# Will this change to a Trainium2 kernel pass its check?

The kernel runs 4 model parts in a row (eva02, gmlpl, whispd, pythia410) on the 8 cores of one Trainium2 chip. It is written with Tile and Bass and kept as a source tree under src/, which a build step joins into one file. The check builds it, runs it in the instruction-level simulator with the race detector on, and compares the outputs with a reference. The source before the change passes.

## The change

~~~diff
--- a/src/common/constants.py
+++ b/src/common/constants.py
@@ -10,9 +10,9 @@
         self.power = zone.take("power", [128, 1], F32)
         self.ones = zone.take("ones_row", [1, 128], BF16)
         self.prime = zone.take("prime", [1, 1], F32)
-        self.many = zone.take("ones_rows", [32, 128], BF16)
-        self.even = zone.take("even", [32, 16], BF16)
-        self.odd = zone.take("odd", [1, 16], BF16)
+        self.many = zone.take("ones_rows", [48, 128], BF16)
+        self.even = zone.take("even", [48, 16], BF16)
+        self.odd = zone.take("odd", [48, 16], BF16)
         nc.gpsimd.memset(self.ident32[:], 1.0)
         nc.gpsimd.affine_select(out=self.ident32[:], in_=self.ident32[:], pattern=[[-1, 128]], compare_op=Alu.is_equal, fill=0.0, base=0, channel_multiplier=1)
         nc.vector.tensor_copy(self.ident[:], self.ident32[:])
--- a/src/common/own.py
+++ b/src/common/own.py
@@ -18,7 +18,7 @@
 def add_rows(env, s, k, ps, land, n, a, picks=None):
     for b in range(n):
         for h in range(2):
-            mm = env.nc.tensor.matmul(ps[h], lhsT=picks[:, b, :] if picks else pick(k, n, b, a), rhs=land[:, b, ps.cols(h)], start=False, stop=b == n - 1)
+            mm = env.nc.tensor.matmul(ps[h], lhsT=picks[:, b, :] if picks is not None else pick(k, n, b, a), rhs=land[:, b, ps.cols(h)], start=False, stop=b == n - 1)
     return [s.pe(mm)] * 2
 def sum_rows(env, s, k, ps, land, n, a, seeds):
     seed_rows(env, s, ps, seeds)
--- a/src/eva02/ffn.py
+++ b/src/eva02/ffn.py
@@ -1,8 +1,6 @@
 from concourse.mybir import AluOpType as Alu
 from concourse.mybir import ActivationFunctionType as Act
-from src.common import shared_stats
 from src.common.section import wait
-from src.common.warm import BANK, prime
 from src.eva02 import config as c
 class Gate:
     def __init__(self, env, s, p, k, w, pair_of, free=None):
@@ -50,29 +48,6 @@
         return self.statistics(i, self.product(i, silu))
     def activate(self, i):
         return self.multiply(i, self.silu(i))
-class LastSlot:
-    def __init__(self, env, p, k, w, pair):
-        self.env, self.p, self.k, self.w, self.pair, self.i = env, p, k, w, pair, w.n - 1
-    def start(self, s):
-        self.gate = Gate(self.env, s, self.p, self.k, self.w, {self.i: self.pair})
-        self.gate.biases()
-        for kt in range(c.KT):
-            self.gate.block(kt)
-        prime(self.env, s, self.k, Act.Silu)
-        s.keep([self.gate.done[self.i], self.gate.silu(self.i)], self.env.arena.pairs[self.pair])
-    def multiply(self, s):
-        self.gate.s = s
-        self.made = self.gate.multiply(self.i, None)
-        return self.made
-    def turn_out(self, s):
-        t = s.used[BANK] = shared_stats.turn_out(self.env, s, self.k, self.w.hst, self.w.st_rows, BANK, self.made, s.used.get(BANK))
-        s.keep(t, *self.env.arena.homes([BANK]))
-def normalize(env, s, w, mv_ready):
-    wait(env.nc.vector, mv_ready)
-    for i in range(w.n):
-        t = s.dve(env.nc.vector.tensor_scalar(out=w.hid[:, i, :], in0=w.hid[:, i, :], scalar1=w.mv[:, i, 0:1], scalar2=w.mv[:, i, 1:2], op0=Alu.subtract, op1=Alu.mult))
-    s.keep(t, w.mv, w.hid)
-    return t
 def turn_hidden(env, s, p, k, w, i, bank, ready, on_act):
     nc, cols = env.nc, slice(i * 128, (i + 1) * 128)
     ps = env.arena.bank16(bank, c.FFK * 128, c.FFW).rearrange("p (j n) -> p j n", j=c.FFK)
--- a/src/eva02/own.py
+++ b/src/eva02/own.py
@@ -33,27 +33,28 @@
 def low(env, s, w):
     t = s.pool(env.nc.gpsimd.tensor_tensor(out=w.xo[:], in0=w.x1[:], in1=high(w.x1), op=Alu.subtract))
     s.keep(t, w.x1, w.xo)
-def scale(env, s, p, k, w, bank):
-    nc, n = env.nc, w.own
-    mean, r, shift = (w.mv[:, i:i + 1] for i in range(3))
-    t = power(env, s, r, c.EPS, k.power[:n], s.dve(nc.vector.bn_aggr(out=w.mv[:, 0:2], in_=w.st_own[:])))
+def scale(env, s, p, k, w, bank, slots):
+    nc, rows = env.nc, slice(16 * slots.start, 16 * slots.stop)
+    n = rows.stop - rows.start
+    mean, r, shift = (w.mv[rows, i:i + 1] for i in range(3))
+    t = power(env, s, r, c.EPS, k.power[rows], s.dve(nc.vector.bn_aggr(out=w.mv[rows, 0:2], in_=w.st_own[rows])))
     s.keep(t, w.st_own, k.power)
     wait(nc.vector, t)
-    s.dve(nc.vector.tensor_scalar(out=w.diag[:, 0, :], in0=k.ident[:n, :n], scalar1=r, scalar2=None, op0=Alu.mult))
+    s.dve(nc.vector.tensor_scalar(out=w.diag[rows, 0, :n], in0=k.ident[rows, rows], scalar1=r, scalar2=None, op0=Alu.mult))
     wait(nc.vector, s.dve(nc.vector.tensor_scalar(out=shift, in0=mean, scalar1=r, scalar2=-1.0, op0=Alu.mult, op1=Alu.mult)))
-    t = s.dve(nc.vector.tensor_scalar(out=w.diag[:, 1, :], in0=k.ident[:n, :n], scalar1=shift, scalar2=None, op0=Alu.mult))
+    t = s.dve(nc.vector.tensor_scalar(out=w.diag[rows, 1, :n], in0=k.ident[rows, rows], scalar1=shift, scalar2=None, op0=Alu.mult))
     s.keep(t, w.mv)
-    rows, lin = env.arena.bank(bank, n), env.arena.bank(bank, 64 + n, 16)[:, 64:]
+    spread, lin = env.arena.bank(bank, n), env.arena.bank(bank, 64 + n, 16)[:, 64:]
     wait(nc.tensor, t, s.used.get(bank))
-    nc.tensor.matmul(rows, lhsT=k.many[:n, :], rhs=w.diag[:, 0, :], start=True, stop=True)
-    nc.tensor.matmul(lin, lhsT=k.even[:n, :], rhs=w.diag[:, 1, :], start=True, stop=False)
-    t = s.pe(nc.tensor.matmul(lin, lhsT=k.odd[:], rhs=k.ones[:, :n], start=False, stop=True))
-    s.keep(t, w.diag, k.many, k.even, k.odd, k.ones)
+    nc.tensor.matmul(spread, lhsT=k.many[rows, :], rhs=w.diag[rows, 0, :n], start=True, stop=True)
+    nc.tensor.matmul(lin, lhsT=k.even[rows, :], rhs=w.diag[rows, 1, :n], start=True, stop=False)
+    t = s.pe(nc.tensor.matmul(lin, lhsT=k.odd[rows, :], rhs=k.ident[rows, rows], start=False, stop=True))
+    s.keep(t, w.diag, k.many, k.even, k.odd, k.ident)
     wait(nc.vector, t)
-    for b in range(w.n):
-        s.dve(nc.vector.tensor_tensor(out=w.pick[:, b, :], in0=pick(k, w.n, b), in1=rows, op=Alu.mult))
-    t = s.used[bank] = s.dve(nc.vector.tensor_copy(w.lin[:], lin))
-    s.keep(t, w.pick, w.lin, k.picks[16][0], *env.arena.homes([bank]))
+    for i, b in enumerate(slots):
+        s.dve(nc.vector.tensor_tensor(out=w.pick[:, b, :n], in0=pick(k, len(slots), i), in1=spread, op=Alu.mult))
+    t = s.used[bank] = s.dve(nc.vector.tensor_copy(w.lin[:, rows], lin))
+    s.keep(t, w.pick, w.lin, k.ident, k.picks[16][0], *env.arena.homes([bank]))
 def gain_and_bias(env, s, p, k, banks, free):
     nc, a = env.nc, env.arena
     wait(nc.vector, free)
@@ -72,17 +73,15 @@
     s.keep(u, p.gbrow)
 def seed_ffn(env, s, p, k, w, pair, whole):
     eye = k.ident[:32, :32]
-    seeds = [(k.ones[:, :32], p.brow[1])]
+    seeds = [(k.ones[:, :32], p.brow[1]), (w.lin[:, :32], p.gb)] + [(eye, high(w.x1)), (eye, w.xo)] * whole
+    t = seed_rows(env, s, Halves(env.arena, pair, 32, 512), seeds)
+    s.keep(t, p.brow[1], w.lin, p.gb, k.ones, env.arena.pairs[pair])
     if whole:
-        seeds += [(eye, high(w.x1)), (eye, w.xo), (w.lin[:], p.gb)]
-    t = seed_rows(env, s, Halves(env.arena, pair, 32, 512), seeds)
-    s.keep(t, p.brow[1], k.ones, env.arena.pairs[pair])
-    if whole:
-        s.keep(t, w.x1, w.xo, w.lin, p.gb, k.ident)
+        s.keep(t, w.x1, w.xo, k.ident)
 def sum_ffn(env, s, k, w, pair):
-    ps, picks = Halves(env.arena, pair, 32, 512), getattr(w, "pick", None)
-    ticks = add_rows(env, s, k, ps, w.land, 2, 16, picks)
-    s.keep(ticks[-1], w.land, picks or k.picks[16][0])
+    ps = Halves(env.arena, pair, 32, 512)
+    ticks = add_rows(env, s, k, ps, w.land, 2, 16, w.pick)
+    s.keep(ticks[-1], w.land, w.pick)
     return ps, ticks
 def add_residual(env, s, w, ps, ticks, rows=slice(0, 32)):
     for h in range(2):
@@ -92,9 +91,9 @@
     return t
 def rest(env, s, p, k, w, pair):
     ps = Halves(env.arena, pair, 16, 512)
-    seed_rows(env, s, ps, [(k.ones[:, :16], p.brow[1])])
-    ticks = add_rows(env, s, k, ps, w.land[:, 2:3, :], 1, 16)
-    s.keep(ticks[-1], w.land, k.picks[16][0], p.brow[1], k.ones)
+    seed_rows(env, s, ps, [(k.ones[:, :16], p.brow[1]), (w.lin[:, 32:48], p.gb)])
+    ticks = add_rows(env, s, k, ps, w.land[:, 2:3, :], 1, 16, w.pick[:, 2:3, :16])
+    s.keep(ticks[-1], w.land, w.pick, w.lin, p.gb, p.brow[1], k.ones)
     add_residual(env, s, w, ps, ticks, slice(32, 48))
 def copy_out(env, s, w, ps, ready, pair):
     for h in range(2):
--- a/src/eva02/pieces.py
+++ b/src/eva02/pieces.py
@@ -1,28 +1,56 @@
+from concourse.mybir import AluOpType as Alu
 from concourse.mybir import ActivationFunctionType as Act
 from src.common.section import wait
 from src.eva02 import config as c
 class Pieces:
     def __init__(self, env, p, k, w):
-        self.env, self.nc, self.p, self.k, self.w = env, env.nc, p, k, w
+        self.env, self.nc, self.p, self.k, self.w, self.last = env, env.nc, p, k, w, w.n - 1
     def down(self, fill):
         for j in range(c.FFK):
-            fill.add(lambda s, bank, j=j: self.turn_hidden(s, bank, j))
-        for i in range(self.w.n - 1):
+            fill.add(lambda s, bank, j=j: self.turn_hidden(s, bank, (j,), range(self.last)))
+        for i in range(self.last):
             for h in range(2):
                 fill.add(lambda s, bank, i=i, h=h: self.down_half(s, bank, i, h), needs=i + h == 0)
     def rest(self, fill):
+        for g in range(2):
+            fill.add(lambda s, bank, g=g: self.gate_half(s, bank, g))
+        fill.add(lambda s, bank: self.turn_hidden(s, bank, range(c.FFK), (self.last,)), needs=True)
         for h in range(2):
-            fill.add(lambda s, bank, h=h: self.down_half(s, bank, self.w.n - 1, h))
-    def turn_hidden(self, s, bank, j):
-        nc, p, w = self.nc, self.p, self.w
-        ps = self.env.arena.bank16(bank, w.n * 128, c.FFW)
-        for i in range(w.n):
-            tr = nc.tensor.transpose(ps[:, i * 128:(i + 1) * 128], w.hid[:, i, j * c.FFW:(j + 1) * c.FFW], self.k.ident[:])
+            fill.add(lambda s, bank, h=h: self.down_half(s, bank, self.last, h), needs=h == 0)
+    def gate_half(self, s, bank, g):
+        nc, p, w, i = self.nc, self.p, self.w, self.last
+        ps = self.env.arena.bank(bank, c.FF)
+        nc.tensor.matmul(ps, lhsT=self.k.ones[:], rhs=p.bgu[:, g, :], start=True, stop=False)
+        for kt in range(c.KT):
+            mm = nc.tensor.matmul(ps, lhsT=w.ht[:, kt, i * 128:(i + 1) * 128], rhs=p.wgu[:, kt, g, :], start=False, stop=kt == c.KT - 1)
+        t = s.pe(mm)
+        s.keep(t, w.ht, p.wgu, p.bgu, self.k.ones)
+        yield
+        silu = p.silu[0]
+        if g == 0:
+            wait(nc.scalar, t)
+            u = self.made = s.act(nc.scalar.activation(out=silu[:], in_=ps, func=Act.Silu))
+            self.section = s
+            s.keep(u, silu)
+            return u
+        wait(nc.vector, t, self.made if s is self.section else None)
+        u = s.dve(nc.vector.tensor_tensor(out=w.hid[:, i, :], in0=ps, in1=silu[:], op=Alu.mult))
+        wait(nc.vector, u)
+        v = s.dve(nc.vector.bn_stats(out=w.hst[:, i, :], in_=w.hid[:, i, :]))
+        s.keep(v, w.hid, w.hst, silu)
+        return v
+    def turn_hidden(self, s, bank, blocks, slots):
+        nc, p, w, n = self.nc, self.p, self.w, len(slots) * 128
+        ps = self.env.arena.bank16(bank, len(blocks) * n, c.FFW).rearrange("p (j n) -> p j n", n=n)
+        for at, j in enumerate(blocks):
+            for b, i in enumerate(slots):
+                tr = nc.tensor.transpose(ps[:, at, b * 128:(b + 1) * 128], w.hid[:, i, j * c.FFW:(j + 1) * c.FFW], self.k.ident[:])
         t = s.pe(tr)
+        s.keep(t, w.hid, self.k.ident)
         yield
         wait(nc.scalar, t)
-        u = s.act(nc.scalar.activation(out=w.hidt[:, j, :], in_=ps, func=Act.Identity, scale=p.cols2("g_hid", j), bias=p.cols2("b_hid", j)))
-        s.keep(t, w.hid, self.k.ident)
+        for at, j in enumerate(blocks):
+            u = s.act(nc.scalar.activation(out=w.hidt[:, j, slots[0] * 128:slots[0] * 128 + n], in_=ps[:, at, :], func=Act.Identity, scale=p.cols2("g_hid", j)))
         s.keep(u, w.hidt, p.cols2.cols)
         return u
     def down_half(self, s, bank, i, h):
--- a/src/eva02/plan.py
+++ b/src/eva02/plan.py
@@ -1,7 +1,6 @@
 from src.common.arena import F32
 from src.common.columns import Columns
 from src.common.norm import NormBuffers, STATS
-from src.common.shared_stats import landing
 from src.eva02 import config as c
 class Plan:
     def __init__(self, env, k):
@@ -45,7 +44,7 @@
         self.w = {w: Wave(env, a["wave_" + w], k, w) for w in c.WAVES}
         self.gbcol = t("e_gbcol", [c.FFW, c.FFK, 2])
         self.gbrow = a["wave_a"].take("e_gbrow", [2, c.D])
-        self.gb = a["wave_a"].take("e_gb", [16, c.D])
+        self.gb = a["wave_b"].take("e_gb", [16, c.D])
         self.cols = Columns(env, a["main"], "e", 6, [(n, s("eva02_" + n), 128) for n in ("b_q", "b_k", "b_v")])
 class Wave:
     def __init__(self, env, zone, k, w):
@@ -66,16 +65,11 @@
         self.ln = NormBuffers(zone, f"e_ln2_{w}", own, c.D, k.power)
         self.hid = t(f"e_hid_{w}", [128, n, c.FF])
         self.hst = t(f"e_hst_{w}", [128, n, STATS], F32)
-        if w == "a":
-            self.st_own = t("e_st_own", [own, 8, STATS], F32)
-            self.mv = t("e_mv_a", [own, 3], F32)
-            self.diag = t("e_diag", [own, 2, own])
-            self.pick = t("e_pick", [128, n, own])
-            self.lin = t("e_lin", [16, own])
-        else:
-            self.st_rows = t(f"e_str_{w}", [n * STATS, 128], F32)
-            self.st_all = landing(zone, f"e_sta_{w}", n)
-            self.mv = t(f"e_mv_{w}", [128, n, 2], F32)
+        self.st_own = t(f"e_st_own_{w}", [own, 8, STATS], F32)
+        self.mv = t(f"e_mv_{w}", [own, 3], F32)
+        self.diag = t(f"e_diag_{w}", [own, 2, 32])
+        self.pick = t(f"e_pick_{w}", [128, n, 32])
+        self.lin = t(f"e_lin_{w}", [16, own])
         self.hidt = t(f"e_hidt_{w}", [c.FFW, c.FFK, n * 128])
         self.out = env.arena["link"].take(f"e_out_{w}", [own, c.D])
 
--- a/src/eva02/steps.py
+++ b/src/eva02/steps.py
@@ -1,5 +1,4 @@
 from concourse.mybir import ActivationFunctionType as Act
-from src.common import shared_stats
 from src.common.rows import turn_slots
 from src.common.section import Section, wait
 from src.common.warm import prime, warm
@@ -93,10 +92,6 @@
 def gate(env, k, p, wave, slots, pair_of):
     with Section(env, f"eva_gate_{wave}") as s:
         gate_slots(env, s, k, p, p.w[wave], slots, pair_of)
-def gate_last(env, last):
-    with Section(env, "eva_gate_last") as s:
-        last.start(s)
-        env.rank_on(env.nc.vector)
 def gate_and_down(env, k, p, pair):
     w, wb, pairs = p.w["a"], p.w["b"], env.arena.pairs
     with Section(env, "eva_gate_a") as s:
@@ -117,21 +112,13 @@
             ffn.down_slot(env, s, p, w, i, i, turned[i], hid[i])
         s.keep(own.sum_attention(env, s, k, wb, pair), pairs[pair])
         own.gain_and_bias(env, s, p, k, (6, 7), turned)
-def scale(env, k, p):
-    with Section(env, "eva_scale") as s:
-        env.fill.put(s, 1)
-        own.scale(env, s, p, k, p.w["a"], 6)
+def scale(env, k, p, wave, slots, bank, pieces=0):
+    with Section(env, f"eva_scale_{wave}") as s:
+        env.fill.put(s, pieces)
+        own.scale(env, s, p, k, p.w[wave], bank, slots)
 def seeds(env, k, p, pair):
     with Section(env, "eva_seeds") as s:
         own.seed_ffn(env, s, p, k, p.w["a"], pair, True)
-def collect_hidden(env, k, p, wave):
-    w = p.w[wave]
-    with Section(env, f"eva_norm_{wave}") as s:
-        done, mv = shared_stats.collect(env, s, k, w.st_all, w.mv, w.n, 6, c.EPS)
-        s.keep(done, env.arena.pairs[3])
-        s.keep(mv, w.mv)
-        env.fill.put(s, 1)
-        warm(env, s, k, 2)
 def finish(env, k, p, wave, pair, norm, idle=0):
     w = p.w[wave]
     with Section(env, f"eva_out_{wave}") as s:
--- a/src/gmlpl/steps.py
+++ b/src/gmlpl/steps.py
@@ -5,20 +5,15 @@
 from src.common.warm import prime, warm
 from src.gmlpl import config as c
 from src.gmlpl import output, project, spatial
-def project_in(env, k, p, wave, last):
+def project_in(env, k, p, wave):
     w, pairs = p.w[wave], env.arena.pairs
     with Section(env, f"gmlp_in_{wave}") as s:
         prime(env, s, k, Act.Gelu_apprx_tanh)
         v = project.GateHalf(env, s, p, k, w)
-        env.fill.put(s, 1)
-        used = last.multiply(s)
-        def ahead():
-            v.biases()
-            last.turn_out(s)
-        ready = turn_slots(env, s, k, w.rows, w.ht, (4, 5, 6), p.cols, "g_a", "b_a", (1, 3, 5), v.block, extra=ahead)
+        ready = turn_slots(env, s, k, w.rows, w.ht, (4, 5, 6), p.cols, "g_a", "b_a", (1, 3, 5), v.block, extra=v.biases)
         s.keep(ready, p.cols.cols)
         st = v.activate()
-        spatial.turn_positions(env, s, p, k, (2, 3, 4, 5), [ready, used])
+        spatial.turn_positions(env, s, p, k, (2, 3, 4, 5), ready)
         t = shared_stats.turn_out(env, s, k, w.vst, w.st_rows, 6, st, ready)
         s.keep(t, pairs[3])
 def project_main(env, k, p, wave):
@@ -31,15 +26,12 @@
         done, mv = shared_stats.collect(env, s, k, w.st_all, w.mv, w.n, 6, c.EPS)
         s.keep(done, env.arena.pairs[3])
         spatial.norm_gate(env, s, p, w, mv)
-def mix(env, k, p, between):
+def mix(env, k, p):
     w, pairs = p.w["a"], env.arena.pairs
     with Section(env, "gmlp_mix_a") as s:
         ps_done, mv = shared_stats.collect(env, s, k, w.st_all, w.mv, w.n, 6, c.EPS)
         s.keep(ps_done, pairs[3])
-        done = between(s)
-        warm(env, s, k, 3)
-        wait(env.nc.tensor, done)
-        env.fill.put(s, 3, (7, 3, 2))
+        env.fill.put(s, 5, (7, 3, 2))
         warm(env, s, k, 1)
         normed = spatial.norm_gate(env, s, p, w, mv)
         mixed = spatial.mix(env, s, p, k, w, (4, 5, 6), normed, ps_done)
--- a/src/schedule.py
+++ b/src/schedule.py
@@ -10,7 +10,6 @@
 from src.eva02 import load as eload
 from src.eva02 import steps as eva
 from src.eva02.attention import Pipeline
-from src.eva02.ffn import LastSlot, normalize
 from src.eva02.pieces import Pieces as EvaPieces
 from src.eva02.plan import Plan as EvaPlan
 from src.gmlpl import config as gc
@@ -34,6 +33,7 @@
 ZONES = (("const", 1792), ("front", 43520), ("main", 22528), ("wave_a", 33920), ("wave_b", 44288), ("side", 58496), ("link", 8192))
 ORDERED = {mybir.EngineType.PE, mybir.EngineType.Activation, mybir.EngineType.DVE, mybir.EngineType.Pool}
 TO_DRAM = "R (b a) d -> S b (R a) d"
+STATS_TO_OWNERS = "R (S a) b s -> S (b a) R s"
 def program(env, k, stream, e, g, w, q):
     ea, eb, ga, gb = e.w["a"], e.w["b"], g.w["a"], g.w["b"]
     pipe = Pipeline(env, e, k, 2)
@@ -65,7 +65,7 @@
         m.scatter(eb.part[:], a=16)
     with meet(env, "a", ea.st_own[:], ea.land[:]) as m:
         eva.gate_and_down(env, k, e, 2)
-        m.scatter(ea.hst[:], "R (S a) b s -> S (b a) R s", a=16)
+        m.scatter(ea.hst[:], STATS_TO_OWNERS, a=16)
         m.scatter(ea.part[:], a=16)
     eva.low(env, e, "a")
     with meet(env, "b", e.gb[:], eb.rows[0][:]) as m:
@@ -73,7 +73,7 @@
         eva.own_norm(env, k, e, "b", 2)
         m.gather(eb.xn[0][:], SPREAD, a=16)
     env.fill.urge(g.cols.piece(env, k.ident))
-    eva.scale(env, k, e)
+    eva.scale(env, k, e, "a", range(2), 6, pieces=1)
     eva.pieces(env, k, 2, (7, 0))
     eva.seeds(env, k, e, 1)
     gload.wout(env, g, stream, after=ea.land)
@@ -84,27 +84,25 @@
     with meet(env, "b", env.y0[0:2]) as m:
         m.gather(ea.out[:], TO_DRAM, a=16)
     eva.gate(env, k, e, "b", [0], (0, 2))
-    last = LastSlot(env, e, k, eb, 1)
-    with meet(env, "a", eb.st_all[:], ga.st_all[:]) as m:
-        eva.gate(env, k, e, "b", [1], (0, 2))
-        eva.gate_last(env, last)
-        gmlp.project_in(env, k, g, "a", last)
-        m.gather(eb.st_rows[:], stats_of(eb.st_all))
+    with meet(env, "a", ga.st_all[:]) as m:
+        gmlp.project_in(env, k, g, "a")
         m.gather(ga.st_rows[:], stats_of(ga.st_all))
     wenter.residual_rows(env, w)
     wload.output_weights(env, w, stream, "o", after=ga.st_all)
     pload.down(env, q, stream, 0)
     gmlp.project_main(env, k, g, "a")
-    eva.collect_hidden(env, k, e, "b")
+    eva.gate(env, k, e, "b", [1], (0, 0))
     down = EvaPieces(env, e, k, eb)
     down.down(env.fill)
-    with meet(env, "a", w.land[:, 0, :], ga.land[:], w.xb[:], env.y1[0:2], eb.land[:, 0:2, :], w.mg[:]) as m:
-        gmlp.mix(env, k, g, lambda s: normalize(env, s, eb, None))
+    with meet(env, "a", eb.st_own[0:32], w.land[:, 0, :], ga.land[:], w.xb[:], env.y1[0:2], eb.land[:, 0:2, :], w.mg[:]) as m:
+        m.scatter(eb.hst[:, 0:2, :], STATS_TO_OWNERS, a=16)
+        gmlp.mix(env, k, g)
         m.scatter(g.part3[:], whisp.TO_OWNERS, a=wc.OWN)
         gmlp.partials(env, k, g)
         m.scatter(ga.part[:], a=16)
         whisp.enter_rows(env, k, w, g.bout, 1)
         m.gather(w.y1[:], whisp.TO_ALL)
+        eva.scale(env, k, e, "b", range(2), 6)
         eva.pieces(env, k, 2, (7, 5))
         gmlp.finish(env, k, g, "a", ea.out, 1)
         m.gather(ga.out[:], TO_DRAM, a=16)
@@ -115,14 +113,16 @@
         pload.keys(env, q, stream, pcache.CHUNKS[:3], after=w.xn)
         m.gather(w.mix[:], STATS)
     down.rest(env.fill)
-    enter = Enter(env, g, k, gb)
-    with meet(env, "a", gb.rows[0][:], w.pays[:]) as m:
+    with meet(env, "a", gb.rows[0][:], w.pays[:], eb.st_own[32:48]) as m:
         norm = OwnNorm(env, gb)
         eva.finish(env, k, e, "b", 2, norm)
         whisp.cross_enter(env, k, w, lambda s: norm.apply(s, eb.out, None))
         m.gather(gb.xn[0][:], SPREAD, a=16)
         whisp.cross_attend(env, k, w)
         m.scatter(w.pay[:], "R (S a) n -> S a R n", a=wc.OWN)
+        eva.pieces(env, k, len(env.fill.left), (7, 6))
+        m.scatter(eb.hst[:, 2:3, :], STATS_TO_OWNERS, a=16)
+    enter = Enter(env, g, k, gb)
     wload.output_weights(env, w, stream, "co", after=w.mixt)
     pload.keys(env, q, stream, pcache.CHUNKS[3:])
     pload.down(env, q, stream, 1)
@@ -148,6 +148,7 @@
         m.gather(w.y2own[:], whisp.TO_ALL)
     pload.values(env, q, stream, 0, after=w.y)
     with meet(env, "b", env.y0[2:5]) as m:
+        eva.scale(env, k, e, "b", range(2, 3), 6)
         eva.finish_rest(env, k, e, 1)
         m.gather(eb.out[:], TO_DRAM, a=16)
     pcache.tables(env, q)
~~~

## Review

The change moves the wave b hidden statistics of eva02 to owner cores, with eva.scale for wave b. What order of sections and meets does the old src/schedule.py give from line 101, up to the last use of wave b of eva02?

~~~text
$ cat -n src/schedule.py | sed -n '101,180p'
101	    with meet(env, "a", w.land[:, 0, :], ga.land[:], w.xb[:], env.y1[0:2], eb.land[:, 0:2, :], w.mg[:]) as m:
102	        gmlp.mix(env, k, g, lambda s: normalize(env, s, eb, None))
103	        m.scatter(g.part3[:], whisp.TO_OWNERS, a=wc.OWN)
104	        gmlp.partials(env, k, g)
105	        m.scatter(ga.part[:], a=16)
106	        whisp.enter_rows(env, k, w, g.bout, 1)
107	        m.gather(w.y1[:], whisp.TO_ALL)
108	        eva.pieces(env, k, 2, (7, 5))
109	        gmlp.finish(env, k, g, "a", ea.out, 1)
110	        m.gather(ga.out[:], TO_DRAM, a=16)
111	        whisp.self_norm(env, k, w)
112	        m.scatter(eb.part[:, 0:2, :], a=16)
113	        whisp.self_attend(env, k, w)
114	        eva.store(env, ea)
115	        pload.keys(env, q, stream, pcache.CHUNKS[:3], after=w.xn)
116	        m.gather(w.mix[:], STATS)
117	    down.rest(env.fill)
118	    enter = Enter(env, g, k, gb)
119	    with meet(env, "a", gb.rows[0][:], w.pays[:]) as m:
120	        norm = OwnNorm(env, gb)
121	        eva.finish(env, k, e, "b", 2, norm)
122	        whisp.cross_enter(env, k, w, lambda s: norm.apply(s, eb.out, None))
123	        m.gather(gb.xn[0][:], SPREAD, a=16)
124	        whisp.cross_attend(env, k, w)
125	        m.scatter(w.pay[:], "R (S a) n -> S a R n", a=wc.OWN)
126	    wload.output_weights(env, w, stream, "co", after=w.mixt)
127	    pload.keys(env, q, stream, pcache.CHUNKS[3:])
128	    pload.down(env, q, stream, 1)
129	    pload.attention_weights(env, q, stream, after=w.pays)
130	    with meet(env, "a", w.xn[:]) as m:
131	        whisp.join(env, k, w, enter)
132	        m.gather(w.xn2[:], whisp.TO_ALL)
133	    pload.up(env, q, stream, after=w.xn)
134	    pload.values(env, q, stream, 1)
135	    pload.bias_rows(env, q, stream)
136	    gmlp.store(env, ga)
137	    eva.columns(env, k, q.cols)
138	    pythia.turn_keys(env, k, q, pcache.CHUNKS[:3], warmers=3)
139	    with meet(env, "a", gb.st_all[:], w.land[:, 0, :], eb.land[:, 2:3, :], w.y[:]) as m:
140	        m.gather(gb.st_rows[:], stats_of(gb.st_all))
141	        whisp.feed_forward(env, k, w, lambda s: pcache.clear(env, s, q))
142	        m.scatter(w.pd[:], whisp.TO_OWNERS, a=wc.OWN)
143	        m.scatter(eb.part[:, 2:3, :], a=16)
144	        whisp.seed_finish(env, k, w)
145	        gmlp.norm_gate(env, k, g, "b")
146	        pythia.turn_keys(env, k, q, pcache.CHUNKS[3:], (4, 5), (0, 1, 2))
147	        whisp.finish(env, k, w)
148	        m.gather(w.y2own[:], whisp.TO_ALL)
149	    pload.values(env, q, stream, 0, after=w.y)
150	    with meet(env, "b", env.y0[2:5]) as m:
151	        eva.finish_rest(env, k, e, 1)
152	        m.gather(eb.out[:], TO_DRAM, a=16)
153	    pcache.tables(env, q)
154	    GmlpPieces(env, g, k, gb).output(env.fill)
155	    eva.pieces(env, k, 3)
156	    with meet(env, "a", gb.land[:], q.land[:, 0, :], env.y1[2:4], q.y[:]) as m:
157	        pythia.tokens(env, k, q, w.y)
158	        eva.pieces(env, k, len(env.fill.left))
159	        m.scatter(gb.part[:], a=16)
160	        whisp.store(env, w)
161	        eva.store(env, eb)
162	        pythia.attend(env, k, q, lambda s: own_rows(env, s, g, k, gb, eb.out, 1))
163	        m.scatter(q.part[:], whisp.TO_OWNERS, a=pc.OWN)
164	        m.gather(gb.out[:], TO_DRAM, a=16)
165	        pythia.finish(env, k, q)
166	        m.gather(q.yown[:], whisp.TO_ALL)
167	    gmlp.store(env, gb)
168	    pythia.store(env, q)
169	def run(tc, ins, outs):
170	    env = Env(tc, ins, outs, ZONES)
171	    nc = env.nc
172	    env.y0 = nc.dram_tensor("y0_all", [ec.SLOTS, 128, ec.D], dt.bfloat16, addr_space="Shared")
173	    env.y1 = nc.dram_tensor("y1_all", [gc.TILES, 128, gc.D], dt.bfloat16, addr_space="Shared")
174	    with tc.manual_schedule(engines=ORDERED):
175	        k = Constants(env, env.arena["const"])
176	        stream, env.fill = Stream(env), Fill(env)
177	        e, g = EvaPlan(env, k), GmlpPlan(env, k)
178	        env.block_diagonal = env.arena["wave_a"].end - 9216
179	        w = WhispPlan(env, k)
180	        q = PythiaPlan(env, k)
~~~

The change keeps EvaPieces for wave b and adds to it the gate and the turn of the last slot. What tiles and zones does src/eva02/plan.py give wave b before the change?

~~~text
$ cat -n src/eva02/plan.py | sed -n '1,80p'
1	from src.common.arena import F32
2	from src.common.columns import Columns
3	from src.common.norm import NormBuffers, STATS
4	from src.common.shared_stats import landing
5	from src.eva02 import config as c
6	class Plan:
7	    def __init__(self, env, k):
8	        a, s = env.arena, env.src
9	        t = a["front"].take
10	        self.x = [t(f"e_x{i}", [128, c.D]) for i in range(c.SLOTS)]
11	        self.xn = [t(f"e_xn{i}", [128, c.D]) for i in range(c.SLOTS)]
12	        self.ht = t("e_ht", [128, c.KT, c.TOKENS])
13	        self.wk, self.wq, self.wv = (t(f"e_w{n}", [128, c.KT, c.COLS]) for n in "kqv")
14	        self.cs = t("e_cs", [128, 2, c.SLOTS, 32])
15	        self.csx = t("e_csx", [128, 2, c.SLOTS, 128])
16	        self.ga16 = t("e_ga16", [128, 2, c.KT])
17	        self.ga = t("e_ga", [128, 2, c.KT], F32)
18	        self.raw = t("e_rawk", [128, c.TOKENS])
19	        self.ln1 = [NormBuffers(a["front"], f"e_ln1_{i}", 128, c.D, k.power) for i in range(c.SLOTS)]
20	        self.turnsin = [t("e_turnsin0", [128, c.TOKENS])]
21	        a["front"].rewind()
22	        self.wgu = t("e_wgu", [128, c.KT, 2, c.FF])
23	        self.wdown = t("e_wdown", [c.FFW, c.FFK, c.D])
24	        t = a["main"].take
25	        self.brow = [None, t("e_brow1", [1, c.D])]
26	        self.bgu = t("e_bgu", [1, 2, c.FF])
27	        self.silu = [t(f"e_silu{i}", [128, c.FF]) for i in range(2)]
28	        vec = [(n, s("eva02_" + n), 128) for n in ("g_m", "b_m")] + [(n, s("eva02_" + n), c.FFW) for n in ("g_hid", "b_hid")]
29	        self.cols2 = Columns(env, a["main"], "e2", 6, vec)
30	        env.main_free = a["main"].at
31	        self.brow[0] = t("e_brow0", [1, c.D])
32	        self.cos = t("e_cos", [128, c.TOKENS])
33	        self.sin = t("e_sin", [128, c.TOKENS])
34	        self.rot = t("e_rot", [128, 128])
35	        self.turnsin.append(t("e_turnsin1", [128, 384]))
36	        self.bq8 = t("e_bq8", [128, 1], F32)
37	        self.kk = t("e_kk", [128, c.TOKENS])
38	        self.v = t("e_v", [128, c.SLOTS, c.COLS])
39	        self.neg = [t(f"e_neg{i}", [128, 1], F32) for i in range(2)]
40	        self.sum = [t(f"e_sum{i}", [128, 1], F32) for i in range(2)]
41	        self.p = [t(f"e_p{i}", [128, c.TOKENS]) for i in range(2)]
42	        self.pt = [t(f"e_pt{i}", [128, c.TOKENS]) for i in range(2)]
43	        self.wo = t("e_wo", [128, c.D])
44	        env.eva_part_end = {}
45	        self.w = {w: Wave(env, a["wave_" + w], k, w) for w in c.WAVES}
46	        self.gbcol = t("e_gbcol", [c.FFW, c.FFK, 2])
47	        self.gbrow = a["wave_a"].take("e_gbrow", [2, c.D])
48	        self.gb = a["wave_a"].take("e_gb", [16, c.D])
49	        self.cols = Columns(env, a["main"], "e", 6, [(n, s("eva02_" + n), 128) for n in ("b_q", "b_k", "b_v")])
50	class Wave:
51	    def __init__(self, env, zone, k, w):
52	        t, n, own = zone.take, len(c.WAVES[w]), c.own_rows(w)
53	        self.name, self.slots, self.own, self.n = w, c.WAVES[w], own, n
54	        self.land = t(f"e_land_{w}", [128, n, c.D])
55	        parts, width = range(c.PARTS[w]), c.D // c.PARTS[w]
56	        self.rows = [t(f"e_rows{i}_{w}", [128, n, width]) for i in parts]
57	        self.ht = t(f"e_ht2_{w}", [128, c.KT, n * 128])
58	        self.part = t(f"e_part_{w}", [128, n, c.D])
59	        env.eva_part_end[w] = zone.at
60	        self.raw = t(f"e_raw_{w}", [128, n * 128])
61	        self.q = t(f"e_q_{w}", [128, n * 128])
62	        self.mixt = t(f"e_mixt_{w}", [128, n * 128])
63	        self.xo = t(f"e_xo_{w}", [own, c.D])
64	        self.x1 = t(f"e_x1_{w}", [own, c.D], F32)
65	        self.xn = [t(f"e_xn2{i}_{w}", [own, width]) for i in parts]
66	        self.ln = NormBuffers(zone, f"e_ln2_{w}", own, c.D, k.power)
67	        self.hid = t(f"e_hid_{w}", [128, n, c.FF])
68	        self.hst = t(f"e_hst_{w}", [128, n, STATS], F32)
69	        if w == "a":
70	            self.st_own = t("e_st_own", [own, 8, STATS], F32)
71	            self.mv = t("e_mv_a", [own, 3], F32)
72	            self.diag = t("e_diag", [own, 2, own])
73	            self.pick = t("e_pick", [128, n, own])
74	            self.lin = t("e_lin", [16, own])
75	        else:
76	            self.st_rows = t(f"e_str_{w}", [n * STATS, 128], F32)
77	            self.st_all = landing(zone, f"e_sta_{w}", n)
78	            self.mv = t(f"e_mv_{w}", [128, n, 2], F32)
79	        self.hidt = t(f"e_hidt_{w}", [c.FFW, c.FFK, n * 128])
80	        self.out = env.arena["link"].take(f"e_out_{w}", [own, c.D])
~~~

What constants does src/eva02/config.py give for slots, waves, FFK, FFW and FF?

~~~text
$ grep -rnE '^[A-Z_, 0-9]+ =|^def |return' src/eva02/config.py
1:ORDER = (1, 2, 3, 4, 0)
2:SLOTS = len(ORDER)
3:TOKENS = 128 * SLOTS
4:D = 1024
5:KT = D // 128
6:HEADS = 2
7:HD = 64
8:COLS = HEADS * HD
9:FF = 336
10:FFK, FFW = 3, 112
11:EPS = 1e-6
12:PARTS = {"a": 2, "b": 1}
13:WAVES = {"a": (0, 1), "b": (2, 3, 4)}
14:ALL8 = ("core_a", "core_b", "hbm")
15:SHARDS = {
22:def own_rows(wave):
23:    return 16 * len(WAVES[wave])
~~~

The pieces go through Fill. Where is Fill defined, and where are put, urge, add and left used?

~~~text
$ grep -rnE 'class Fill|fill\.(put|urge|add|left)|eva\.pieces|def pieces|class Section|class meet|def meet' src
src/gmlpl/steps.py:13:        env.fill.put(s, 1)
src/gmlpl/steps.py:42:        env.fill.put(s, 3, (7, 3, 2))
src/gmlpl/pieces.py:10:            env.fill.add(lambda s, bank, kt=kt: self.turn(s, bank, kt))
src/gmlpl/pieces.py:12:            env.fill.add(lambda s, bank, i=i: self.gate(s, bank, i), needs=i == 0)
src/gmlpl/pieces.py:14:            env.fill.add(lambda s, bank, m=m: self.main(s, bank, m))
src/gmlpl/pieces.py:68:            fill.add(lambda s, bank, m=m: self.mix(s, bank, m))
src/gmlpl/pieces.py:71:                fill.add(lambda s, bank, i=i, h=h: self.partial(s, bank, i, h), needs=i + h == 0)
src/schedule.py:75:    env.fill.urge(g.cols.piece(env, k.ident))
src/schedule.py:77:    eva.pieces(env, k, 2, (7, 0))
src/schedule.py:108:        eva.pieces(env, k, 2, (7, 5))
src/schedule.py:155:    eva.pieces(env, k, 3)
src/schedule.py:158:        eva.pieces(env, k, len(env.fill.left))
src/common/warm.py:17:class Fill:
src/common/section.py:26:class Section:
src/common/exchange.py:18:def meet(env, stream, *dsts):
src/whispd/source.py:8:            fill.add(lambda s, bank, kt=kt: self.turn(s, bank, kt))
src/whispd/source.py:10:            fill.add(lambda s, bank, g=g, halves=halves: self.keys(s, bank, g, halves), needs=halves == (0,))
src/whispd/source.py:12:            fill.add(lambda s, bank, i=i: self.values(s, bank, i))
src/whispd/steps.py:19:        env.fill.put(s, len(env.fill.left), (7, 5))
src/whispd/steps.py:46:        env.fill.put(s, 2, (7, 5))
src/whispd/steps.py:60:        env.fill.put(s, 2, (7, 6))
src/whispd/steps.py:66:            env.fill.put(s, 1)
src/whispd/steps.py:71:        env.fill.put(s, len(env.fill.left), (6, 7))
src/whispd/cross_attention.py:20:    env.fill.put(s, 1, hold=True)
src/pythia410/steps.py:13:        env.fill.put(s, 3, (7, 5, 3)) or warm(env, s, k, 8)
src/pythia410/steps.py:16:        env.fill.put(s, len(env.fill.left))
src/eva02/steps.py:55:def pieces(env, k, n, banks=(7, 6), warmers=0):
src/eva02/steps.py:58:            env.fill.put(s, n, banks)
src/eva02/steps.py:122:        env.fill.put(s, 1)
src/eva02/steps.py:133:        env.fill.put(s, 1)
src/eva02/own.py:27:        env.fill.put(s, 2, (7, 4))
src/eva02/attention.py:65:        if u % 3 == 0 or self.env.fill.left:
src/eva02/attention.py:92:            self.env.fill.urge(self.rows.pop(0))
src/eva02/attention.py:122:            self.env.fill.put(self.s) or warm(self.env, self.s, self.k, self.warmers)
src/eva02/attention.py:131:        self.env.fill.put(self.s)
src/eva02/attention.py:136:        self.env.fill.put(self.s, 2, (7, 6))
src/eva02/attention.py:139:            self.env.fill.urge(cols.piece(self.env, self.k.ident))
src/eva02/attention.py:141:        self.env.fill.put(self.s, len(columns), (6, 7))
src/eva02/attention.py:148:        self.env.fill.put(self.s, len(self.env.fill.first), (7, 6, 1, 0))
src/eva02/pieces.py:9:            fill.add(lambda s, bank, j=j: self.turn_hidden(s, bank, j))
(42 lines in all)
~~~

With 3 slots, 48 own rows, e_hid_b and e_ht2_b lie in wave_b, and line 177 of src/schedule.py builds GmlpPlan beside EvaPlan. Which gmlpl tiles of wave b share their bytes?

~~~text
$ cat -n src/gmlpl/plan.py | sed -n '1,75p'
1	from concourse import bass
2	from src.common.arena import F32
3	from src.common.columns import Columns
4	from src.common.norm import NormBuffers, STATS
5	from src.common.shared_stats import landing
6	from src.gmlpl import config as c
7	class Plan:
8	    def __init__(self, env, k):
9	        a, s = env.arena, env.src
10	        t = a["front"].take
11	        env.gmlp_weights = a["front"].at
12	        self.win = t("g_win", [128, c.KT, 2, c.CH])
13	        self.wout = t("g_wout", [128, c.CK, c.D])
14	        at = a["front"].at
15	        self.wpos = t("g_wpos", [128, c.TILES, c.TOKENS])
16	        env.gmlp_positions = at, a["front"].at
17	        self.wt = t("g_wt", [128, c.TILES, c.TOKENS])
18	        self.gs = t("g_gs", [128, c.CH])
19	        self.bs = t("g_bs", [128, c.CH])
20	        self.v = [t(f"g_v{i}", [128, c.CH]) for i in range(c.TILES)]
21	        t = a["link"].take
22	        self.bv = t("g_bv", [1, c.CH])
23	        self.bpos = t("g_bpos", [1, c.TOKENS])
24	        self.bout = t("g_bout", [1, c.D])
25	        me = env.rank_on(env.nc.sync)
26	        vec = [(n, s("gmlpl_" + n + "0"), 128) for n in ("g_a", "b_a")]
27	        vec += [("b_u", env.ins["gmlpl_b_in0"][bass.ds(me * c.CH, c.CH)], 128)]
28	        self.cols = Columns(env, a["link"], "g", 6, vec)
29	        for w in c.WAVES:
30	            a["wave_" + w].rewind()
31	        self.w = {w: Wave(env, a["wave_" + w], k, w, env.eva_part_end[w]) for w in c.WAVES}
32	        self.part3 = a["wave_a"].take("g_part3", [96, c.D])
33	class Wave:
34	    def __init__(self, env, zone, k, w, clear):
35	        t, n = zone.take, len(c.WAVES[w])
36	        self.name, self.tiles, self.n = w, c.WAVES[w], n
37	        self.tokens = slice(self.tiles[0] * 128, self.tiles[-1] * 128 + 128)
38	        parts, width = range(c.PARTS[w]), c.D // c.PARTS[w]
39	        self.xn = [t(f"g_xn{i}_{w}", [c.OWN, width]) for i in parts]
40	        self.part = t(f"g_part_{w}", [128, n, c.D])
41	        self.out = t(f"g_out_{w}", [c.OWN, c.D])
42	        self.ln = NormBuffers(zone, f"g_ln_{w}", c.OWN, c.D, k.power)
43	        self.rows = [t(f"g_rows{i}_{w}", [128, n, width]) for i in parts]
44	        self.ht = t(f"g_ht_{w}", [128, c.KT, n * 128])
45	        self.land = t(f"g_land_{w}", [128, n, c.D])
46	        self.u = t(f"g_u_{w}", [128, c.CK, n * 128])
47	        self.vst = t(f"g_vst_{w}", [128, n, STATS], F32)
48	        self.st_rows = t(f"g_str_{w}", [n * STATS, 128], F32)
49	        self.st_all = landing(zone, f"g_sta_{w}", n)
50	        zone.rewind(max(zone.at, clear))
51	        self.mv = t(f"g_mv_{w}", [128, n, 2], F32)
~~~

The uses of Fill were listed in part, with its class at line 17 of src/common/warm.py. How do put, add, needs, hold and urge choose banks and step the pieces?

~~~text
$ cat -n src/common/warm.py | sed -n '1,80p'
1	from src.common.section import wait
2	BANK = 7
3	def warm(env, s, k, n):
4	    if not n:
5	        return None
6	    from_ident = k.ident[:].unsqueeze(1).to_broadcast([128, 4, 128])
7	    wait(env.nc.tensor, s.used.get(BANK))
8	    for _ in range(n):
9	        mm = env.nc.tensor.matmul(env.arena.bank(BANK), lhsT=k.ident[:], rhs=from_ident, start=True, stop=True)
10	    t = s.pe(mm)
11	    s.keep(t, k.ident, *env.arena.homes([BANK]))
12	    return t
13	def prime(env, s, k, func):
14	    wait(env.nc.scalar, s.primed)
15	    s.primed = s.act(env.nc.scalar.activation(out=k.prime[:], in_=k.ones[:, :1], func=func))
16	    s.keep(s.primed, k.prime, k.ones)
17	class Fill:
18	    def __init__(self, env):
19	        self.env, self.first, self.left, self.held = env, [], [], []
20	    def add(self, work, needs=False):
21	        self.left.append((work, needs))
22	    def urge(self, work):
23	        self.first.append((work, False))
24	    def put(self, s, n=1, banks=(BANK,), hold=False):
25	        found = bool(self.first or self.left)
26	        for i in range(min(n, len(self.first) + len(self.left))):
27	            bank = banks[i % len(banks)]
28	            work, needs = (self.first or self.left).pop(0)
29	            self.settle(s, None if needs else bank)
30	            wait(self.env.nc.tensor, *(s.used.values() if needs else [s.used.get(bank)]))
31	            body = work(s, bank)
32	            next(body)
33	            self.held.append((bank, body))
34	            if not hold:
35	                self.settle(s, bank)
36	        return found
37	    def settle(self, s, bank=None):
38	        for held in [h for h in self.held if bank in (None, h[0])]:
39	            self.held.remove(held)
40	            try:
41	                next(held[1])
42	            except StopIteration as stop:
43	                s.used[held[0]] = stop.value
44	                s.keep(stop.value, *self.env.arena.homes([held[0]]))
~~~

The put calls at whispd/steps.py lines 19 to 71 were listed, and Fill.put takes pieces in order. How many pieces does each whispd section take, and with which banks?

~~~text
$ cat -n src/whispd/steps.py | sed -n '1,80p'
1	from concourse.mybir import ActivationFunctionType as Act
2	from src.common.norm import row_norm
3	from src.common.own import Halves, add_rows, copy_halves, seed_rows
4	from src.common.section import Section, wait
5	from src.common.warm import prime, warm
6	from src.whispd import config as c
7	from src.whispd import cross_attention, enter, ffn, self_attention
8	from src.whispd.block import back, heads_t, low_part, norm_sum, turn
9	TO_OWNERS = "R (S a) n -> S (R a) n"
10	TO_ALL = "R a n -> S (R a) n"
11	def enter_rows(env, k, p, bias, pair, idle=0):
12	    with Section(env, "whisp_enter") as s:
13	        warm(env, s, k, idle)
14	        enter.own_rows(env, s, p, k, bias, pair)
15	def self_norm(env, k, p):
16	    with Section(env, "whisp_norm") as s:
17	        t = row_norm(env, s, [p.ln[0]], [(p.xb[:], p.xn[:], None)], c.EPS)
18	        s.keep(t, p.xb, p.xn)
19	        env.fill.put(s, len(env.fill.left), (7, 5))
20	        warm(env, s, k, 4)
21	def self_attend(env, k, p):
22	    with Section(env, "whisp_self") as s:
23	        ready = turn(env, s, p, k, p.xn, p.ht, (4, 6), "g_a", "b_a", None)
24	        warm(env, s, k, 1)
25	        s.keep(ready, p.xn)
26	        prime(env, s, k, Act.Exp)
27	        keys, queries = self_attention.project(env, s, p, k, ready)
28	        wait(env.nc.tensor, ready)
29	        self_attention.masks(env, s, p, k, (0, 1))
30	        self_attention.attend(env, s, p, k, keys, queries)
31	def cross_enter(env, k, p, beside):
32	    with Section(env, "whisp_cross_in") as s:
33	        seed_rows(env, s, Halves(env.arena, 0, c.T, 384), [(k.ones[:, :c.T], p.brow[0]), (k.ident[:c.T, :c.T], p.xb)])
34	        warm(env, s, k, 3)
35	        s.keep(self_attention.turn_mix(env, s, p, k, 5), p.mixt)
36	        warm(env, s, k, 2)
37	        s.keep(s.now("pe"), p.brow[0], p.xb, k.ones, env.arena.pairs[0])
38	        beside(s)
39	def cross_attend(env, k, p):
40	    a = env.arena
41	    with Section(env, "whisp_cross") as s:
42	        ps = Halves(a, 0, c.T, 384)
43	        ticks = back(env, s, ps, p.mixt, p.wo, None)
44	        s.keep(ticks[-1], p.mixt, p.wo)
45	        t = norm_sum(env, s, p.ln[1], ps, ticks, p.hi, p.xn)
46	        env.fill.put(s, 2, (7, 5))
47	        ready = turn(env, s, p, k, p.xn, p.ht, (4, 6), "g_c", "b_c", t)
48	        warm(env, s, k, 1)
49	        low = low_part(env, s, ps, p.hi, p.lo)
50	        s.keep(ready, p.xn)
51	        prime(env, s, k, Act.Exp)
52	        qs, = heads_t(env, s, p, p.ht, ready, (p.q, p.wcq, (2, 3), "b_cq", 0.125, None))
53	        s.keep(s.now("pe"), p.wcq, p.ht)
54	        warm(env, s, k, 1)
55	        cross_attention.attend(env, s, p, k, [qs, low, ready])
56	def join(env, k, p, other):
57	    a = env.arena
58	    with Section(env, "whisp_join") as s:
59	        prime(env, s, k, Act.Exp)
60	        env.fill.put(s, 2, (7, 6))
61	        ps = Halves(a, 0, c.OWN, 384)
62	        mine = k.own[c.OWN][:]
63	        seed_rows(env, s, ps, [(k.ones[:, :c.OWN], p.brow[1]), (mine, p.hi), (mine, p.lo)])
64	        def beside():
65	            prime(env, s, k, Act.Gelu_apprx_tanh)
66	            env.fill.put(s, 1)
67	        u = cross_attention.weigh(env, s, p, 4, cross_attention.join(env, s, p, k, beside))
68	        ticks = back(env, s, ps, p.cmixt, p.wco, u)
69	        s.keep(ticks[-1], p.cmixt, p.wco, p.brow[1], p.hi, p.lo, k.own[c.OWN], k.ones)
70	        t = norm_sum(env, s, p.ln[2], ps, ticks, p.oh, p.xn2)
71	        env.fill.put(s, len(env.fill.left), (6, 7))
72	        low = low_part(env, s, ps, p.oh, p.ol)
73	        other.out(s, 5, other.stats(s))
74	        s.keep(t, p.xn2)
75	        s.keep(low, a.pairs[0])
76	def feed_forward(env, k, p, beside):
77	    with Section(env, "whisp_ffn") as s:
78	        ready = turn(env, s, p, k, p.xn, p.ht, (4, 6), "g_m", "b_m", None)
79	        beside(s)
80	        warm(env, s, k, 3)
~~~

Fill.put with hold leaves a piece unsettled. What does src/whispd/cross_attention.py place between the held piece at line 20 and its settle?

~~~text
$ cat -n src/whispd/cross_attention.py | sed -n '1,80p'
1	from concourse.mybir import AluOpType as Alu
2	from concourse.mybir import ActivationFunctionType as Act
3	from src.common.arena import BF16
4	from src.common.env import AX
5	from src.common.section import wait
6	from src.common.warm import warm
7	from src.whispd import config as c
8	def attend(env, s, p, k, queries):
9	    nc, a = env.nc, env.arena
10	    stats = p.pay[:, c.COLS // 2:]
11	    out = a.bank(6, c.COLS, c.T).rearrange("p (h e) -> p h e", h=c.HEADS)
12	    scored, expd, turned, copied, valued = [], [], [], [], []
13	    wait(nc.tensor, queries)
14	    for h in range(c.HEADS):
15	        g, r = c.head_rows(h)
16	        for i in range(2):
17	            mm = nc.tensor.matmul(a.pair(h, 384, c.T)[:, i, :], lhsT=p.q[g][r:r + 64, :], rhs=p.ckt[g][r:r + 64, i * 384:(i + 1) * 384], start=True, stop=True)
18	        scored.append(s.pe(mm))
19	    warm(env, s, k, 2)
20	    env.fill.put(s, 1, hold=True)
21	    for h in range(c.HEADS):
22	        ps = a.pair(h, 384, c.T)
23	        wait(nc.vector, scored[h])
24	        top = s.dve(nc.vector.tensor_reduce(out=stats[:, h:h + 1], in_=ps, axis=AX.XY, op=Alu.max, negate=True))
25	        wait(nc.scalar, top)
26	        expd.append(s.act(nc.scalar.activation(out=p.cp[h][:].rearrange("p (i n) -> p i n", i=2), in_=ps, func=Act.Exp, bias=stats[:, h:h + 1], accum_out=stats[:, 3 + h:4 + h])))
27	    env.fill.settle(s)
28	    def turn(h):
29	        pt = a.bank16(2 * h, c.ST * c.T).rearrange("p (s t) -> p s t", s=c.ST)
30	        wait(nc.tensor, expd[h])
31	        for i in range(c.ST):
32	            tr = nc.tensor.transpose(pt[:, i, :], p.cp[h][:, i * 128:(i + 1) * 128], k.ident[:c.T, :c.T])
33	        turned.append(s.pe(tr))
34	        wait(nc.vector, turned[h], valued[h - 2] if h > 1 else None)
35	        copied.append(s.dve(nc.vector.tensor_copy(p.cpt[h % 2][:], pt)))
36	    def values(h):
37	        wait(nc.tensor, copied[h])
38	        for i in range(c.ST):
39	            mm = nc.tensor.matmul(out[:, h, :], lhsT=p.cpt[h % 2][:, i, :], rhs=p.cv[:, i, h * 64:(h + 1) * 64], start=i == 0, stop=i == c.ST - 1)
40	        valued.append(s.pe(mm))
41	    turn(0), turn(1), values(0), turn(2), values(1), values(2)
42	    wait(nc.vector, expd)
43	    r = s.dve(nc.vector.reciprocal(p.sum[:], stats[:, 3:6]))
44	    wait(nc.vector, r, valued[-1])
45	    done = s.dve(nc.vector.tensor_tensor(out=p.pay[:, :c.COLS // 2].bitcast(BF16).rearrange("p (h e) -> p h e", h=c.HEADS), in0=out, in1=p.sum[:].unsqueeze(2).to_broadcast([c.T, c.HEADS, 64]), op=Alu.mult))
46	    s.keep(valued[-1], *p.q, *p.ckt, p.cv, *p.cp, *p.cpt, k.ident)
47	    s.keep(done, p.pay, p.sum, *a.pairs[:4])
48	    return done
49	def join(env, s, p, k, beside):
50	    nc = env.nc
51	    stats = p.pays[:, :, c.COLS // 2:].rearrange("p (i j) s -> p i j s", i=2)
52	    neg, tot = stats[:, :, :, 0:3], stats[:, :, :, 3:6]
53	    view = lambda i, n: p.fm[:, i, :n * 12].rearrange("p (i j s) -> p i j s", i=n, j=4)
54	    low, w, den = view(0, 1), view(1, 2), view(2, 1)
55	    both = [c.OWN, 2, 4, 3]
56	    def dve(inst):
57	        t = s.dve(inst)
58	        wait(nc.vector, t)
59	        return t
60	    dve(nc.vector.tensor_tensor(out=low, in0=neg[:, 0:1], in1=neg[:, 1:2], op=Alu.min))
61	    t = dve(nc.vector.tensor_tensor(out=w, in0=low.to_broadcast(both), in1=neg, op=Alu.subtract))
62	    wait(nc.scalar, t)
63	    wait(nc.vector, s.act(nc.scalar.activation(out=p.fm[:, 1, :], in_=p.fm[:, 1, :], func=Act.Exp)))
64	    beside()
65	    dve(nc.vector.tensor_tensor(out=w, in0=w, in1=tot, op=Alu.mult))
66	    dve(nc.vector.tensor_tensor(out=den, in0=w[:, 0:1], in1=w[:, 1:2], op=Alu.add))
67	    dve(nc.vector.reciprocal(p.fm[:, 3, :12], p.fm[:, 2, :12]))
68	    dve(nc.vector.tensor_tensor(out=w, in0=w, in1=view(3, 1).to_broadcast(both), op=Alu.mult))
69	    shape = [c.OWN, 24, c.OWN]
70	    done = s.dve(nc.vector.tensor_tensor(out=p.share[:], in0=k.ident[:c.OWN, :c.OWN].unsqueeze(1).to_broadcast(shape), in1=p.fm[:, 1, :].unsqueeze(2).to_broadcast(shape), op=Alu.mult))
71	    s.keep(done, p.fm, k.ident)
72	    return done
73	def weigh(env, s, p, bank, ready):
74	    nc = env.nc
75	    ps = env.arena.bank(bank, c.KT * c.OWN).rearrange("p (k t) -> p k t", k=c.KT)
76	    wait(nc.tensor, ready)
77	    for n in range(12):
78	        kt, rows = n // 2, slice(64 * (n % 2), 64 * (n % 2) + 64)
79	        for i in range(2):
80	            heads = p.pays[:, 4 * i + n // 3, :c.COLS // 2].bitcast(BF16)
~~~

The enlarged constants even and odd feed new matmuls on rows 32 to 48. How does src/common/constants.py fill even, odd, many and picks?

~~~text
$ cat -n src/common/constants.py | sed -n '1,60p'
1	from concourse import bass
2	from concourse.mybir import AluOpType as Alu
3	from src.common.arena import BF16, F32
4	from src.common.env import AX
5	class Constants:
6	    def __init__(self, env, zone):
7	        nc = env.nc
8	        self.ident = zone.take("ident", [128, 128], BF16)
9	        self.ident32 = zone.take("ident32", [128, 128], F32)
10	        self.power = zone.take("power", [128, 1], F32)
11	        self.ones = zone.take("ones_row", [1, 128], BF16)
12	        self.prime = zone.take("prime", [1, 1], F32)
13	        self.many = zone.take("ones_rows", [32, 128], BF16)
14	        self.even = zone.take("even", [32, 16], BF16)
15	        self.odd = zone.take("odd", [1, 16], BF16)
16	        nc.gpsimd.memset(self.ident32[:], 1.0)
17	        nc.gpsimd.affine_select(out=self.ident32[:], in_=self.ident32[:], pattern=[[-1, 128]], compare_op=Alu.is_equal, fill=0.0, base=0, channel_multiplier=1)
18	        nc.vector.tensor_copy(self.ident[:], self.ident32[:])
19	        nc.vector.memset(self.ones[:], 1.0)
20	        nc.vector.memset(self.power[:], -0.5)
21	        nc.vector.memset(self.many[:], 1.0)
22	        for tile, first in ((self.even, 0), (self.odd, 1)):
23	            nc.vector.memset(tile[:], 0.0)
24	            nc.vector.memset(tile[:, first::2], 1.0)
25	        self.picks, self.own = {}, {}
26	        for a, width, at in ((16, 80, 32), (12, 12, 0), (6, 6, 0)):
27	            wide = zone.take(f"pick{a}", [8 * a, width], BF16)
28	            self.picks[a] = (wide, at)
29	            if width > a:
30	                nc.vector.memset(wide[:], 0.0)
31	            with nc.allow_low_precision("0 and 1 only"):
32	                nc.vector.tensor_reduce(out=wide[:, at:at + a], in_=self.ident[:8 * a, :8 * a].rearrange("p (r j) -> p j r", r=8), axis=AX.X, op=Alu.add)
33	        for a in (12, 6):
34	            self.own[a] = zone.take(f"own{a}", [8 * a, a], BF16)
35	        self.half = zone.take("half", [96, 48], BF16)
36	    def select(self, env):
37	        nc = env.nc
38	        me = env.rank_on(nc.gpsimd)
39	        for a, tile in self.own.items():
40	            nc.gpsimd.tensor_copy(tile[:], self.ident[:8 * a, bass.ds(me * a, a)])
41	        nc.gpsimd.tensor_copy(self.half[:], self.ident[:96, bass.ds(me // 4 * 48, 48)])
~~~

The gmlpl Wave starts at the front of the zone wave_b. Which sizes does src/gmlpl/config.py give for OWN, WAVES, PARTS and CH?

~~~text
$ grep -rnE = src/gmlpl/config.py
1:ALL8 = ("core_a", "core_b", "hbm")
2:D = 768
3:KT = D // 128
4:CH = 384
5:CK = CH // 128
6:INNER = 3072
7:TILES = 4
8:TOKENS = 128 * TILES
9:EPS = 1e-5
10:WAVES = {"a": (0, 1), "b": (2, 3)}
11:OWN = 32
12:PARTS = {"a": 2, "b": 1}
13:SHARDS = {"gmlpl_g_s0": (ALL8,), "gmlpl_b_s0": (ALL8,), "gmlpl_w_out0": (ALL8, None)}
~~~

Which tiles does NormBuffers take in src/common/norm.py?

~~~text
$ grep -rnE 'take|def |class |STATS' src/common/norm.py
4:STATS = 6
5:def chunks(n, most=512):
10:class NormBuffers:
11:    def __init__(self, zone, name, rows, n, power):
15:        self.st = zone.take(f"{name}_st", [rows, parts, STATS], F32)
16:        self.mv = zone.take(f"{name}_mv", [rows, 2], F32)
17:def power(env, s, x, eps, power, ready, busy=False):
23:def row_stats(env, s, buf, src, eps, ready=None, busy=False):
38:def row_apply(env, s, buf, out, src, ready, free=None):
44:def row_apply_parts(env, s, buf, outs, src, ready):
54:def row_norm(env, s, bufs, jobs, eps):
~~~

Bank 5 now holds the second gate half in whisp_cross, and the scores of cross_attention.py line 17 reach the pair of banks 4 and 5. Which ticks do turn, low_part and norm_sum give in src/whispd/block.py?

~~~text
$ grep -rnE . src/whispd/block.py
1:from concourse.mybir import AluOpType as Alu
2:from concourse.mybir import ActivationFunctionType as Act
3:from src.common.norm import row_apply, row_stats
4:from src.common.section import wait
5:from src.whispd import config as c
6:def turn(env, s, p, k, src, dst, banks, gain, bias, ready, free=None):
7:    nc, rows = env.nc, src.shape[0]
8:    wait(nc.tensor, ready, free)
9:    out = {}
10:    for kts, bank, on_act in ((tuple(kt for kt in range(c.KT) if kt not in c.ON_ACT), banks[0], False), (c.ON_ACT, banks[1], True)):
11:        ps = env.arena.bank16(bank, len(kts) * rows).rearrange("p (k r) -> p k r", r=rows)
12:        for i, kt in enumerate(kts):
13:            tr = nc.tensor.transpose(ps[:, i, :], src[:, kt * 128:(kt + 1) * 128], k.ident[:rows, :rows])
14:        t = s.pe(tr)
15:        wait(nc.scalar if on_act else nc.vector, t)
16:        for i, kt in enumerate(kts):
17:            if on_act:
18:                u = s.act(nc.scalar.activation(out=dst[:, kt, :], in_=ps[:, i, :], func=Act.Identity, scale=p.cols(gain, kt), bias=p.cols(bias, kt)))
19:            else:
20:                u = s.dve(nc.vector.tensor_scalar(out=dst[:, kt, :], in0=ps[:, i, :], scalar1=p.cols(gain, kt), scalar2=p.cols(bias, kt), op0=Alu.mult, op1=Alu.add))
21:            out[kt] = u
22:        s.keep(u, *env.arena.homes([bank]), p.cols.cols)
23:    s.keep(t, k.ident)
24:    return [out[kt] for kt in c.IN_TURN]
25:def blocks(env, ready):
26:    for i, kt in enumerate(c.IN_TURN):
27:        wait(env.nc.tensor, ready[i])
28:        yield kt, i == 0, i == c.KT - 1
29:def norm_sum(env, s, buf, ps, ticks, hi, xn):
30:    t = row_stats(env, s, buf, [(ps[h], ticks[h]) for h in range(2)], c.EPS)
31:    for h in range(2):
32:        wait(env.nc.scalar, buf.read[h])
33:        high = s.act(env.nc.scalar.copy(hi[:, ps.cols(h)], ps[h]))
34:    return row_apply(env, s, buf, xn[:], hi[:], [t, high])
35:def low_part(env, s, ps, hi, lo):
36:    for h in range(2):
37:        low = s.dve(env.nc.vector.tensor_tensor(out=lo[:, ps.cols(h)], in0=ps[h], in1=hi[:, ps.cols(h)], op=Alu.subtract))
38:    s.keep(low, hi, lo)
39:    return low
40:def heads_t(env, s, p, ht, ready, *jobs):
(68 lines in all)
~~~

Low_part reads on DVE after the gate piece, so its tick covers bank 5. The treatment of a destination at partition 32 stays open, weighed as likely harmless. The remaining question is how the changed kernel comes out in the check.

## Verdict

1. The change sends e_hst_b raw to owners, folds mean and scale into e_pick_b and e_lin_b, and moves the gate of the last slot to pieces.
2. Memory: gmlpl/plan.py lines 39 to 51 put g_rows0_b at 6240 to 9312 of wave_b, while e_ht2_b starts at 12288 (land 6144 + rows 6144). The incoming rows miss the tile still read. Enter is built after the meet.
3. Order of pieces: cross_attend puts two (both gate halves, banks 7 and 5), and cross_attention.py line 20 holds the turn, which needs all used ticks (warm.py line 30), thus the DVE tick of the statistics. The last two go in the new pieces section before the scatters of slot 2.
4. Bank 5: the scores wait for low (block.py line 37), a later DVE tick than the gate half.
5. Earlier pieces: self_norm (steps.py line 19) empties the queue before e_part_b is sent.
6. Constants: even, odd and many are filled whole (constants.py lines 21 to 24), so rows 32 to 48 give shift and one.
7. Open: seven destinations in one meet, the destination at partition 32, and power on partition 32 were not read to the bottom; they weigh most and are likely accepted.

Forecast: passes.

## The check

~~~text
tile_stack_eva02_gmlpl_whispd_pythia410.py: 50 modules, 2845 lines
Relative error of output 0 in the simulator: 5.281e-03
Relative error of output 1 in the simulator: 6.379e-03
Relative error of output 2 in the simulator: 7.812e-03
Relative error of output 3 in the simulator: 8.293e-03
1 passed
~~~

## What the pass rests on

The check passed, so the hazards left open did not fire. The new producer and reader of silu are on two engines inside one Section of whisp_cross. Does the kernel fail when only the wait of the second gate half on self.made is taken away?

In src/eva02/pieces.py gate_half with g 0 lets the scalar engine write p.silu[0] from its bank, and with g 1 the vector engine multiplies that tile into w.hid. Both pieces run in the section whisp_cross, inside which the code itself orders the engines. The wait on self.made is what orders the read after the write. The tick t of the second matmul group does not follow the activation, because that group uses another bank. Without the wait, the vector engine can read silu while the scalar engine writes it, and the race detector should name the pair.

~~~diff
--- a/src/eva02/pieces.py
+++ b/src/eva02/pieces.py
@@ -33,7 +33,7 @@
             self.section = s
             s.keep(u, silu)
             return u
-        wait(nc.vector, t, self.made if s is self.section else None)
+        wait(nc.vector, t)
         u = s.dve(nc.vector.tensor_tensor(out=w.hid[:, i, :], in0=ps, in1=silu[:], op=Alu.mult))
         wait(nc.vector, u)
         v = s.dve(nc.vector.bn_stats(out=w.hst[:, i, :], in_=w.hid[:, i, :]))
~~~

The run should end with a RaceCondition on e_silu0, between the activation on the scalar engine and the tensor_tensor on the vector engine in gate_half of src/eva02/pieces.py, in the section whisp_cross.

~~~text
tile_stack_eva02_gmlpl_whispd_pythia410.py: 50 modules, 2845 lines
E   concourse.bass_interp.WorkerRaceCondition: Worker process crashed during simulation: 2 (exit code 1), 3 (exit code 1), 4 (exit code 1), 5 (exit code 1), 7 (exit code 1)
E   Worker 2 raised bass_rust.RaceCondition: Single-core race (core 1)
E   READ(timed_kernel/e_silu0_158) without proper synchronization with prior op WRITE(timed_kernel/e_silu0_158) which is Activation instruction #123, but this READ is only synchronized with Activation instructions through #122.
E   Prior Instruction I-2523 : ACT Activation wait:S[line_pe]>=189 out=[dt.bfloat16@timed_kernel/e_silu0_158_set:[[336, 128], [1, 336]]] in=[dt.float32@banks4_set:[[512, 128], [1, 336]], 0, 1, 0] func=ActivationFunctionType.Silu  update:S[line_act]++1 layer=timed_kernel
E   Current Instruction I-2534 : DVE TensorTensor wait:S[line_pe]>=190 out=[dt.bfloat16@timed_kernel/e_hid_b_214_set+672:[[1008, 128], [1, 336]]] in=[dt.float32@banks2_set+512:[[1024, 128], [1, 336]], dt.bfloat16@timed_kernel/e_silu0_158_set:[[336, 128], [1, 336]]] op=AluOpType.mult  update:S[line_dve]++1 layer=timed_kernel
E   Prior WRITE AP: PhysicalAccessPattern(ap=[[336, 128], [1, 336]], offset=0, dtype=dt.bfloat16, dynamic_ap_info=None, memref='timed_kernel/e_silu0_158', memsetref='timed_kernel/e_silu0_158_set', shape_register=None, bass_ap=None)
E   Current READ AP: PhysicalAccessPattern(ap=[[336, 128], [1, 336]], offset=0, dtype=dt.bfloat16, dynamic_ap_info=None, memref='timed_kernel/e_silu0_158', memsetref='timed_kernel/e_silu0_158_set', shape_register=None, bass_ap=None)
E   Shadow view of prior WRITE:711
E   Shadow view of current READ:711
E   Prior Instruction Traceback:
E     File "test_sim_stack_eva02_gmlpl_whispd_pythia410.py", line 1161, in test_tile_stack_eva02_gmlpl_whispd_pythia410
E       _rtest()
E     File "test_sim_stack_eva02_gmlpl_whispd_pythia410.py", line 867, in test_tile_stack_eva02_gmlpl_whispd_pythia410
E       _ret = tile_stack_eva02_gmlpl_whispd_pythia410_kernel(tc, ins, outs)
E     File "src/main.py:9, in tile_stack_eva02_gmlpl_whispd_pythia410_kernel
E       schedule__run(tc, ins, outs)
E     File "src/schedule.py:182, in schedule__run
E       schedule__program(env, k, stream, e, g, w, q)
E     File "src/schedule.py:121, in schedule__program
E       whispd_steps__cross_attend(env, k, w)
E     File "src/whispd/steps.py:46, in whispd_steps__cross_attend
E       env.fill.put(s, 2, (7, 5))
E     File "src/common/warm.py:35, in put
E       self.settle(s, bank)
E     File "src/common/warm.py:41, in settle
E       next(held[1])
E     File "src/eva02/pieces.py:32, in gate_half
E       u = self.made = s.act(nc.scalar.activation(out=silu[:], in_=ps, func=eva02_pieces__Act.Silu))
E   Current Instruction Traceback:
E     File "test_sim_stack_eva02_gmlpl_whispd_pythia410.py", line 1161, in test_tile_stack_eva02_gmlpl_whispd_pythia410
E       _rtest()
E     File "test_sim_stack_eva02_gmlpl_whispd_pythia410.py", line 867, in test_tile_stack_eva02_gmlpl_whispd_pythia410
E       _ret = tile_stack_eva02_gmlpl_whispd_pythia410_kernel(tc, ins, outs)
E     File "src/main.py:9, in tile_stack_eva02_gmlpl_whispd_pythia410_kernel
E       schedule__run(tc, ins, outs)
E     File "src/schedule.py:182, in schedule__run
E       schedule__program(env, k, stream, e, g, w, q)
E     File "src/schedule.py:121, in schedule__program
E       whispd_steps__cross_attend(env, k, w)
E     File "src/whispd/steps.py:46, in whispd_steps__cross_attend
...
E     File "src/eva02/pieces.py:37, in gate_half
E       u = s.dve(nc.vector.tensor_tensor(out=w.hid[:, i, :], in0=ps, in1=silu[:], op=eva02_pieces__Alu.mult))
E   caused by RuntimeError: in instruction I-2534: OpDebugInfo(OpDebugInfoData { op_name: None, tensorizer_id: None, filename: Some("tile_stack_eva02_gmlpl_whispd_pythia410.py"), lineno: Some(632), bass_funcname: Some("eva02_pieces__Pieces.gate_half"), kernel_name: Some("test_tile_stack_eva02_gmlpl_whispd_pythia410:timed_kernel"), 
E   (The other workers' errors are in this exception's `raised`, and on stderr.)
1 failed
~~~

## Why

The changed kernel passed with the last slot's gate run as two pieces in whisp_cross. In gate_half of src/eva02/pieces.py the scalar engine writes e_silu0 from bank 7, and the vector engine multiplies it with bank 5 into e_hid_b. The vector engine's wait on self.made orders that read after the write. With that wait alone removed, the run ended in a RaceCondition on e_silu0: the read waited for line_pe at 190 and was synchronized with Activation instructions through #122, while the write was #123. The runs do not isolate the rest of the change, such as the layout of wave_b, the later Enter or the scatters of e_hst_b. In these runs, with the Silu write and its product in one section, the kernel held with the vector engine's wait for the activation's tick and failed without it.

Read before the verdict: src/schedule.py:101-180, src/eva02/plan.py:1-80, src/gmlpl/plan.py:1-75, src/common/warm.py:1-80, src/whispd/steps.py:1-80, src/whispd/cross_attention.py:1-80, src/common/constants.py:1-60.
